# Will this change to a Trainium2 kernel pass its check?

The kernel runs 3 model parts in a row (tinystar, lstm, stablelm) on the 8 cores of one Trainium2 chip. It is written with Tile and Bass and kept as a source tree under src/, which a build step joins into one file. The check builds it, runs it in the instruction-level simulator with the race detector on, and compares the outputs with a reference. The source before the change passes.

## The change

~~~diff
--- a/src/common/norm.py
+++ b/src/common/norm.py
@@ -1,4 +1,3 @@
-from contextlib import nullcontext
 from src.common import moves
 from src.common.types import Act, Alu
 def stats(s, chunks, p, eps):
@@ -12,9 +11,8 @@
     s.dve.wait_self()
     s.dve.mark(nc.vector.tensor_scalar(p.rstd[:], p.mv[:, 1:2], eps, None, Alu.add))
     s.hand(s.dve, p.rstd, p.st, p.mv)
-def power(lanes, c, p, send=None):
-    with lanes.tc.issue_after(send.ins) if send is not None else nullcontext():
-        lanes.nc.gpsimd.tensor_tensor(p.rstd[:], p.rstd[:], c.minus_half[:], Alu.pow)
+def power(lanes, c, p):
+    lanes.nc.gpsimd.tensor_tensor(p.rstd[:], p.rstd[:], c.minus_half[:], Alu.pow)
 def centre(s, out, x, p):
     return s.dve.mark(s.lanes.nc.vector.tensor_scalar(out, x, p.mv[:, 0:1], p.rstd[:, 0:1], Alu.subtract, Alu.mult))
 def turn(s, c, bank, ps, tiles, ready):
--- a/src/duet.py
+++ b/src/duet.py
@@ -52,17 +52,26 @@
         return lambda s: self.decode.spread(s, g)
     def mixed(self, g):
         return lambda s: self.decode.mix(s, g)
+    def taken(self, half):
+        def piece(s):
+            self.decode.take(s, 2 * half)
+            self.decode.take(s, 2 * half + 1)
+            self.decode.new_weights(s, half)
+        return piece
+    def finished(self, half):
+        return lambda s: self.decode.finish(s, half)
     def pieces(self):
         low, high = (0, 1), (2, 3)
         return (
             (self.second_drive, self.pump(3), self.drive(1, low), self.turn(4)),
             (self.drive(1, high), self.own_inputs, self.columns, self.pump(3), self.drive(2, low), self.turn(2), self.decode.prepare),
             (self.product(0), self.drive(2, (2,)), self.first_rows, self.pump(2), self.drive(2, (3,)), self.turned_rows(0), self.turn(4)),
-            (self.statistics, self.pump(3), self.drive(3, low + high), self.turn(2)),
+            (self.pump(3), self.drive(3, low + high), self.turn(2)),
             (self.own_columns, self.pump(3), self.qkv(0), self.qkv(1), self.rotate),
-            (self.pump(3), self.queries, self.product(1), self.scores(0), self.scores(1), self.turned_rows(1), self.rows(0)),
-            (self.pump(3), self.rows(1), self.scores(2), self.scores(3), self.weigh(0), self.weigh(1), self.rows(2, 3), self.spread(0), self.spread(1)),
-            (self.pump(4), self.qkv(2), self.mixed(0), self.weigh(2), self.weigh(3), self.mixed(1), self.spread(2), self.spread(3), self.product(2)),
+            (self.pump(3), self.queries, self.product(1), self.scores(0), self.turned_rows(1), self.rows(0)),
+            (self.pump(3), self.scores(1), self.scores(2), self.rows(1), self.weigh(0), self.weigh(1), self.rows(2), self.spread(0), self.spread(1)),
+            (self.pump(4), self.scores(3), self.rows(3), self.weigh(2), self.weigh(3), self.qkv(2), self.mixed(0), self.mixed(1), self.spread(2),
+             self.taken(0), self.spread(3), self.finished(0), self.mixed(2), self.mixed(3), self.product(2)),
         )
     def sends(self):
         ls, sl, gather = self.ls, self.sl, self.exchange.gather
@@ -79,44 +88,30 @@
             load.small(s, self.ins, sl, self.vectors)
             self.keys.turn(s, 6)
         for n, (pieces, sends) in enumerate(zip(self.pieces(), self.sends())):
-            steps.run(lanes, arena, c, ls, n, self.exchange, pieces, sends)
             if n == 3:
-                norm.power(lanes, c, sl, self.exchange.cc.last_trigger)
+                steps.run(lanes, arena, c, ls, n, self.exchange, pieces, sends, (self.statistics,), lambda: norm.power(lanes, c, sl))
                 with Section(lanes, "centre") as s:
                     heads.turned(s, arena, c, sl)
-        self.mix()
+            else:
+                steps.run(lanes, arena, c, ls, n, self.exchange, pieces, sends)
+        with Section(lanes, "mix") as s:
+            self.taken(1)(s)
+            self.finished(1)(s)
+            self.turned_rows(2)(s)
         for half in range(2):
             self.exchange.gather(sl.mixall[half][:].rearrange("p r u b -> p r (u b)"), sl.mixt[half][:].rearrange("p u b -> p (u b)"))
+        output.run(lanes, arena, sl, 0)
+        with Section(lanes, "rows") as s:
+            self.product(3)(s)
+            self.turned_rows(3)(s)
+            s.sp.wait(s.act, s.act.n)
         self.exchange.to_first(*(outputs.rows(ls, i) for i in range(2, 4)))
+        output.run(lanes, arena, sl, 1)
         outputs.store_tokens()
         for i in range(1, 4):
             outputs.store_rows(i)
-        with Section(lanes, "warm") as s:
-            warm(s, arena, 0, self.c.ident[:], sl.w[2][:, 0:2, :], 5)
-            s.done(s.pe, sl.w[2], self.c.ident)
-        last = []
-        for half in range(2):
-            output.run(lanes, arena, sl, half)
-            rows = slice(half * 64, half * 64 + 64)
-            last.append((sl.y2all[half][rows], sl.y2[half][rows], lambda r, half=half, rows=rows: sl.y2all[half][rows, r, :]))
-        self.exchange.to_first(*last)
+        self.exchange.to_first(*((sl.y2all[half][rows], sl.y2[half][rows], lambda r, half=half, rows=rows: sl.y2all[half][rows, r, :])
+                                 for half, rows in enumerate((slice(0, 64), slice(64, 128)))))
         for half in range(2):
             outputs.store_last(sl.y2all[half], half)
-    def mix(self):
-        d = self.decode
-        with Section(self.lanes, "mix") as s:
-            d.take(s, 0)
-            d.take(s, 1)
-            d.new_weights(s, 0)
-            d.mix(s, 2)
-            d.finish(s, 0)
-            d.mix(s, 3)
-            self.turned_rows(2)(s)
-            d.take(s, 2)
-            d.take(s, 3)
-            d.new_weights(s, 1)
-            d.finish(s, 1)
-            self.product(3)(s)
-            self.turned_rows(3)(s)
-            s.sp.wait(s.dve, s.dve.n)
 
--- a/src/lstm/steps.py
+++ b/src/lstm/steps.py
@@ -1,7 +1,7 @@
 from src.common.order import Section
 from src.common.warm import warm
 from src.lstm import cell
-def run(lanes, arena, c, p, n, exchange, pieces, after):
+def run(lanes, arena, c, p, n, exchange, pieces, after, ahead=(), power=None):
     i, t = divmod(n, 2)
     with Section(lanes, f"step{n}") as s:
         s.early(s.pe, arena.pairs[i % 2])
@@ -19,10 +19,14 @@
             state = p.state[(n - 1) // 2]
             most, ready = cell.back(s, arena, p, i, t, state[:, (n - 1) % 2])
             s.hand(s.pe, state)
+        for piece in ahead:
+            piece(s)
         cell.advance(s, arena, p, i, t, most, ready)
         s.sp.wait(s.dve, s.dve.n)
         for piece in pieces:
             piece(s)
+    if power:
+        power()
     exchange.gather(p.state[i][:, t], p.send[t][:])
     for piece in after:
         piece()
~~~

## Review

The diff rewrites the pieces table and the tail of the run in src/duet.py, moving take, new_weights and finish of the decode object for half 0, and its last two mix calls, into step 7. Which helper functions do those pieces name, and in what order did the old source issue them?

~~~text
$ cat -n src/duet.py | sed -n '1,80p'
1	from src.common import norm
2	from src.common.order import Section
3	from src.common.types import Act
4	from src.common.warm import warm
5	from src.lstm import cell, project, start, steps
6	from src.stablelm import attend, heads, load, output
7	class Duet:
8	    def __init__(self, lanes, arena, c, ls, sl, keys, stream, exchange, ins, vectors):
9	        self.lanes, self.arena, self.c, self.ls, self.sl, self.stream, self.exchange = lanes, arena, c, ls, sl, stream, exchange
10	        self.keys, self.decode = keys, attend.Decode(lanes.nc, arena, c, sl)
11	        self.own, self.vectors, self.ins = lanes.dma(), vectors, ins
12	    def turn(self, n):
13	        return lambda s: self.keys.turn(s, n)
14	    def pump(self, n):
15	        return lambda s: self.stream.pump(s, n)
16	    def drive(self, i, quarters, step=(0, 1)):
17	        return lambda s: cell.drive(s, self.arena, self.c, self.ls, i, quarters, step)
18	    def second_drive(self, s):
19	        self.drive(0, range(4), (1,))(s)
20	    def columns(self, s):
21	        load.columns(s, self.arena, self.c, self.sl, 4)
22	    def warm(self, n):
23	        def piece(s):
24	            warm(s, self.arena, 5, self.c.ident[:], self.ls.w_back[:, 0, :], n)
25	            s.done(s.pe, self.c.ident)
26	        return piece
27	    def own_inputs(self, s):
28	        project.own_columns(s, self.c, self.ls, s.dve)
29	    def product(self, i):
30	        return lambda s: project.product(s, self.arena, self.c, self.ls, i, 7)
31	    def turned_rows(self, i):
32	        return lambda s: project.turned(s, self.arena, self.c, self.ls, i, 7)
33	    def first_rows(self, s):
34	        project.first_rows(s, self.arena, self.c, self.ls, 6)
35	    def statistics(self, s):
36	        heads.statistics(s, self.sl)
37	    def own_columns(self, s):
38	        load.own_input(s, self.c, self.sl, self.own)
39	    def qkv(self, part):
40	        return lambda s: heads.project(s, self.arena, self.c, self.sl, part)
41	    def rotate(self, s):
42	        heads.rotate(s, self.sl)
43	    def queries(self, s):
44	        heads.spread(s, self.arena, self.c, self.sl, self.decode)
45	    def scores(self, g):
46	        return lambda s: self.decode.scores(s, g)
47	    def rows(self, *groups):
48	        return lambda s: self.decode.rows(s, *groups)
49	    def weigh(self, g):
50	        return lambda s: self.decode.weigh(s, g)
51	    def spread(self, g):
52	        return lambda s: self.decode.spread(s, g)
53	    def mixed(self, g):
54	        return lambda s: self.decode.mix(s, g)
55	    def pieces(self):
56	        low, high = (0, 1), (2, 3)
57	        return (
58	            (self.second_drive, self.pump(3), self.drive(1, low), self.turn(4)),
59	            (self.drive(1, high), self.own_inputs, self.columns, self.pump(3), self.drive(2, low), self.turn(2), self.decode.prepare),
60	            (self.product(0), self.drive(2, (2,)), self.first_rows, self.pump(2), self.drive(2, (3,)), self.turned_rows(0), self.turn(4)),
61	            (self.statistics, self.pump(3), self.drive(3, low + high), self.turn(2)),
62	            (self.own_columns, self.pump(3), self.qkv(0), self.qkv(1), self.rotate),
63	            (self.pump(3), self.queries, self.product(1), self.scores(0), self.scores(1), self.turned_rows(1), self.rows(0)),
64	            (self.pump(3), self.rows(1), self.scores(2), self.scores(3), self.weigh(0), self.weigh(1), self.rows(2, 3), self.spread(0), self.spread(1)),
65	            (self.pump(4), self.qkv(2), self.mixed(0), self.weigh(2), self.weigh(3), self.mixed(1), self.spread(2), self.spread(3), self.product(2)),
66	        )
67	    def sends(self):
68	        ls, sl, gather = self.ls, self.sl, self.exchange.gather
69	        rows = lambda i: lambda: self.exchange.to_first(self.outputs.rows(ls, i))
70	        tokens, store = lambda: self.outputs.tokens(self.exchange, ls), self.outputs
71	        return ((), (), (lambda: gather(sl.x[:], ls.first[:]),), (), (rows(0),), (), (rows(1), lambda: store.store_rows(0)), (tokens,))
72	    def run(self, outputs):
73	        self.outputs = outputs
74	        lanes, arena, c, ls, sl = self.lanes, self.arena, self.c, self.ls, self.sl
75	        start.send_inputs(ls, self.exchange)
76	        with Section(lanes, "start_state") as s:
77	            start.start_state(s, arena, c, ls)
78	            c.table(s, Act.Exp)
79	            load.small(s, self.ins, sl, self.vectors)
80	            self.keys.turn(s, 6)
~~~

The table shows the pieces call attend.Decode methods, project.product and project.turned on arena bank 7, and heads.statistics. Since src/duet.py builds the decode object from attend, how do spread, take, new_weights, mix and finish place their banks in src/stablelm/attend.py?

~~~text
$ cat -n src/stablelm/attend.py | sed -n '65,144p'
65	        col = lambda i: p.stat[:, i, g:g + 1]
66	        self.follow(s, s.dve, "weighed", g)
67	        s.dve.mark(nc.vector.tensor_tensor(col(4), col(3), col(2), Alu.add))
68	        s.dve.wait_self()
69	        s.dve.mark(nc.vector.reciprocal(col(4), col(4)))
70	        s.dve.wait_self()
71	        s.dve.mark(nc.vector.tensor_scalar(p.weights[:, g, :], p.weights[:, g, :], col(4), None, Alu.mult))
72	        s.dve.mark(nc.vector.tensor_tensor(col(5), col(2), col(4), Alu.mult))
73	        s.dve.wait_self()
74	        s.dve.mark(nc.vector.transpose(p.back[:, g, :], p.weights[:, g, :]))
75	        s.dve.wait_self()
76	        src = p.back[:, g, :].rearrange("p (r s b) -> p r s b", r=2, s=2)
77	        out = p.px[g][:].rearrange("p r (h s) b -> p h r s b", s=2)
78	        s.act.wait(s.dve, s.dve.n)
79	        for h in range(HEADS):
80	            rows = slice(h * PER, (h + 1) * PER)
81	            moves.copy(s, s.dve if h < 2 else s.act, out[rows, h], src[rows])
82	        for lane in (s.act, s.dve):
83	            self.note(s, lane, "spread", g)
84	            s.done(lane, p.stat, p.weights, p.back, p.px[g])
85	    def mix(self, s, g):
86	        nc, p, bank = self.nc, self.p, MIX[g]
87	        s.claim(s.pe, bank)
88	        self.follow(s, s.pe, "spread", g)
89	        ps = self.arena.bank(bank)[:, 0:8 * PER]
90	        for b in range(g * PER, (g + 1) * PER):
91	            values, at = p.values[b // CHUNK], b % PER * 8
92	            s.arrived(s.pe, values)
93	            for pair in range(2):
94	                last = nc.tensor.matmul(ps[:, at:at + 8], lhsT=values[:, b % CHUNK, pair * P:(pair + 1) * P], rhs=p.px[g][:, pair, :, b % PER],
95	                                        start=at == 0 and pair == 0, stop=b % PER == PER - 1 and pair == 1, skip_group_check=True)
96	        s.pe.mark(last)
97	        self.note(s, s.pe, "mixed", g)
98	        s.done(s.pe, p.px[g], self.arena.pairs[bank // 2], *p.values[PARTS * g:PARTS * (g + 1)])
99	    def take(self, s, g):
100	        p, pair = self.p, self.arena.pairs[MIX[g] // 2]
101	        src = self.arena.bank(MIX[g])[:, 0:8 * PER].rearrange("p (b h s) -> p s h b", h=HEADS, s=2)
102	        for t, lane in enumerate((s.act, s.dve)):
103	            rows = slice(t * E, (t + 1) * E)
104	            self.follow(s, lane, "mixed", g)
105	            moves.copy(s, lane, p.m1[rows, :, g * PER:(g + 1) * PER], src[rows, t])
106	            self.note(s, lane, "taken", g)
107	            s.give(MIX[g], lane)
108	            s.done(lane, p.m1, pair)
109	    def new_weights(self, s, half):
110	        rows = slice(half * 64, half * 64 + 64)
111	        for g in (2 * half, 2 * half + 1):
112	            self.follow(s, s.dve, "spread", g)
113	        s.dve.wait_self()
114	        s.claim(s.pe, 6)
115	        s.give(6, s.dve, regroup(s, self.p, self.arena.bank(6), self.p.stat[:, 5, :], self.p.stat[:, 6, :], half, rows))
116	    def finish(self, s, half):
117	        nc, p = self.nc, self.p
118	        rows = slice(half * 64, half * 64 + 64)
119	        for g in (2 * half, 2 * half + 1):
120	            self.follow(s, s.pe, "taken", g)
121	        s.claim(s.pe, 2 + half)
122	        ps = self.arena.bank(2 + half)[rows, 0:OWN]
123	        for h in range(HEADS):
124	            last = nc.tensor.matmul(ps[:, h * E:(h + 1) * E], lhsT=p.m1[:, h, rows], rhs=p.stack[:], start=h == 0, stop=h == 3, skip_group_check=True)
125	        n = s.pe.mark(last)
126	        heads = lambda t: t.rearrange("p (h e) -> p h e", e=E)
127	        new = heads(p.qkv[rows, 2 * OWN:])
128	        s.claim(s.dve, "qkv")
129	        s.dve.wait_self()
130	        s.dve.mark(nc.vector.tensor_tensor(heads(p.mix32[rows, :]), new, p.stat[rows, 6, :].unsqueeze(2).to_broadcast([64, HEADS, E]), Alu.mult))
131	        s.dve.wait_self()
132	        s.dve.wait(s.pe, n)
133	        n = s.dve.mark(nc.vector.tensor_tensor(p.mixb[rows, :], p.mix32[rows, :], ps, Alu.add))
134	        s.claim(s.pe, 7)
135	        s.pe.wait(s.dve, n)
136	        out = self.arena.bank16(7)[:, 0:P]
137	        n = moves.turn(s, self.c, out, [p.mixb[rows, u * P:(u + 1) * P] for u in range(2)], rows)
138	        s.give(7, s.dve, moves.copy_after(s, s.dve, p.mixt[half][:].rearrange("p u b -> p (u b)"), out, (s.pe, n)))
139	        s.done(s.pe, p.m1, p.stack, p.mixb, self.c.ident, self.arena.pairs[1], self.arena.pairs[3])
140	        s.alone(self.c, s.dve, p.mixt[half])
141	        s.done(s.dve, p.mix32, p.mixb, p.stat, p.qkv, self.arena.pairs[1], self.arena.pairs[3])
~~~

Lines 99-141 show take copying MIX banks into p.m1 on act and dve, and finish claiming banks 2 + half and 7 and claiming qkv on dve. The values of MIX, who writes scores and rows, and what follow and note do are unread. What do lines 1-64 of the same file set for them?

~~~text
$ cat -n src/stablelm/attend.py | sed -n '1,64p'
1	from src.common import moves
2	from src.common.types import P, Act, Alu, Axis
3	from src.stablelm.config import CHUNK, E, HEADS, OWN, PARTS, PER, SCALE
4	from src.stablelm.heads import regroup
5	SCORES = MIX = (4, 5, 0, 1)
6	class Decode:
7	    def __init__(self, nc, arena, c, p):
8	        self.nc, self.arena, self.c, self.p = nc, arena, c, p
9	        self.counts = {}
10	    def note(self, s, lane, *key):
11	        self.counts.setdefault((s, *key), []).append((lane, lane.n))
12	    def follow(self, s, lane, *key):
13	        for other, n in self.counts.get((s, *key), ()):
14	            lane.wait(other, n)
15	    def prepare(self, s):
16	        for t in (self.p.qx, *self.p.px):
17	            s.dve.mark(self.nc.vector.memset(t[:], 0.0))
18	        s.done(s.dve, self.p.qx, *self.p.px)
19	    def scores(self, s, g):
20	        nc, p, bank = self.nc, self.p, SCORES[g]
21	        s.claim(s.pe, bank)
22	        ps = self.arena.bank(bank)[:, 0:P].rearrange("p (h b) -> p h b", b=PER)
23	        for keys in p.keys[PARTS * g:PARTS * (g + 1)]:
24	            s.claim(s.pe, ("turned", keys.name))
25	        self.follow(s, s.pe, "queries")
26	        for b in range(g * PER, (g + 1) * PER):
27	            keys = p.keys[b // CHUNK]
28	            for t in range(2):
29	                last = nc.tensor.matmul(ps[:, :, b % PER], lhsT=keys[:, b % CHUNK, :, t], rhs=p.qx[:, t, :, b], start=b % PER + t == 0,
30	                                        stop=b % PER + t == PER, skip_group_check=True)
31	        s.pe.mark(last)
32	        self.note(s, s.pe, "scored", g)
33	        for keys in p.keys[PARTS * g:PARTS * (g + 1)]:
34	            s.give(keys.name, s.pe)
35	        s.done(s.pe, p.qx, self.arena.pairs[bank // 2], *p.keys[PARTS * g:PARTS * (g + 1)])
36	    def turned_scores(self, g):
37	        return self.arena.bank(SCORES[g])[:, P:2 * P]
38	    def rows(self, s, *groups):
39	        p, counts = self.p, []
40	        for g in groups:
41	            self.follow(s, s.act, "scored", g)
42	            counts.append(moves.copy(s, s.act, p.scores[:, g, :], self.arena.bank(SCORES[g])[:, 0:P]))
43	            s.done(s.act, p.scores, self.arena.pairs[SCORES[g] // 2])
44	        for g, n in zip(groups, counts):
45	            s.pe.wait(s.act, n)
46	            s.pe.mark(self.nc.tensor.transpose(self.turned_scores(g), p.scores[:, g, :], self.c.ident32[:]))
47	            self.note(s, s.pe, "rows", g)
48	            s.done(s.pe, p.scores, self.arena.pairs[SCORES[g] // 2], self.c.ident32)
49	    def weigh(self, s, g):
50	        nc, p, pair = self.nc, self.p, self.arena.pairs[SCORES[g] // 2]
51	        col = lambda i: p.stat[:, i, g:g + 1]
52	        self.follow(s, s.dve, "rows", g)
53	        s.dve.mark(nc.vector.reduce_max(col(1), self.turned_scores(g), axis=Axis.X))
54	        s.dve.wait_self()
55	        n = s.dve.mark(nc.vector.tensor_scalar(col(1), col(1), col(0), -SCALE, Alu.max, Alu.mult))
56	        s.act.wait(s.dve, n)
57	        s.act.mark(nc.scalar.activation(p.weights[:, g, :], self.turned_scores(g), Act.Exp, bias=col(1), scale=SCALE, accum_out=col(3)))
58	        s.act.mark(nc.scalar.activation(col(2), col(0), Act.Exp, bias=col(1), scale=SCALE))
59	        s.give(SCORES[g], s.act)
60	        self.note(s, s.act, "weighed", g)
61	        s.done(s.dve, p.stat, pair)
62	        s.done(s.act, p.stat, p.weights, pair)
63	    def spread(self, s, g):
64	        nc, p = self.nc, self.p
~~~

Lines 10-14 key note and follow by the section, so counts from one section are invisible in another, and lines 5 and 120-138 put banks 2, 3 and 7 beside MIX banks 4, 5, 0 and 1. Where in src/ are done and hand, and who claims or gives which bank?

~~~text
$ grep -rnE '\.(claim|give|alone|early)\(|def (hand|done|arrived)\(' src
src/tinystar/project.py:35:        s.claim(s.pe, 2 + n)
src/tinystar/project.py:46:            s.give(2 + n, lane)
src/tinystar/ffn.py:79:            s.alone(c, lane, p.ht)
src/tinystar/attend.py:37:        self.claim(bank, *([bank + 1] if m > 1 else []))
src/tinystar/attend.py:58:        self.claim(3)
src/tinystar/attend.py:70:        self.claim(bank)
src/tinystar/attend.py:91:            self.claim(bank)
src/tinystar/attend.py:112:        self.claim(3)
src/common/norm.py:21:    s.claim(s.pe, bank)
src/common/warm.py:2:    s.claim(s.pe, bank)
src/common/stream.py:17:            s.give(t.name, s.pe)
src/common/stream.py:40:            s.claim(s.sp, *load.names)
src/common/order.py:42:    def done(self, lane, *tensors):
src/common/order.py:45:    def hand(self, lane, *tensors, skip=0):
src/common/order.py:58:    def arrived(self, lane, tensor):
src/lstm/project.py:14:    s.claim(s.pe, bank)
src/lstm/project.py:19:    s.claim(s.act, "yt read")
src/lstm/project.py:24:    s.give(bank, s.act)
src/lstm/project.py:25:    s.give("yt", s.act, n)
src/lstm/project.py:30:    s.claim(s.pe, bank, "yt")
src/lstm/project.py:32:    s.give("yt read", s.pe, n)
src/lstm/project.py:33:    s.give(bank, s.act, moves.copy_after(s, s.act, p.y1[i][:].rearrange("p t u -> p (t u)"), ps, (s.pe, n)))
src/lstm/project.py:39:    s.claim(s.pe, bank, "yt")
src/lstm/project.py:41:    s.give(bank, s.dve, moves.copy_after(s, s.dve, p.first[:], ps, (s.pe, n)))
src/lstm/cell.py:12:    s.claim(s.pe, ("gates", i % 2))
src/lstm/cell.py:32:    s.give(p.w_back.name, s.pe)
src/lstm/cell.py:49:    s.give(("gates", i % 2), s.act, out)
src/lstm/steps.py:7:        s.early(s.pe, arena.pairs[i % 2])
src/stablelm/output.py:9:        s.early(s.pe, arena.pairs[1])
src/stablelm/attend.py:21:        s.claim(s.pe, bank)
src/stablelm/attend.py:24:            s.claim(s.pe, ("turned", keys.name))
src/stablelm/attend.py:34:            s.give(keys.name, s.pe)
src/stablelm/attend.py:59:        s.give(SCORES[g], s.act)
src/stablelm/attend.py:87:        s.claim(s.pe, bank)
src/stablelm/attend.py:107:            s.give(MIX[g], lane)
src/stablelm/attend.py:114:        s.claim(s.pe, 6)
src/stablelm/attend.py:115:        s.give(6, s.dve, regroup(s, self.p, self.arena.bank(6), self.p.stat[:, 5, :], self.p.stat[:, 6, :], half, rows))
src/stablelm/attend.py:121:        s.claim(s.pe, 2 + half)
src/stablelm/attend.py:128:        s.claim(s.dve, "qkv")
src/stablelm/attend.py:134:        s.claim(s.pe, 7)
(55 lines in all)
~~~

The grep gives src/common/order.py as the home of done and hand, and shows claims of 7, yt and qkv. Printed lines do not show how claims clear between sections. What do early, done, hand, claim, give and the section entry and exit of src/common/order.py actually wait on?

~~~text
$ cat -n src/common/order.py | sed -n '1,80p'
1	class Lane:
2	    def __init__(self, engine, sem):
3	        self.engine, self.sem, self.n, self.seen = engine, sem, 0, {}
4	    def mark(self, inst, by=1):
5	        inst.then_inc(self.sem, by)
6	        self.n += by
7	        return self.n
8	    def wait(self, other, n):
9	        if n > self.seen.get(other, 0):
10	            self.engine.wait_ge(other.sem, n)
11	            self.seen[other] = n
12	    def wait_self(self):
13	        self.wait(self, self.n)
14	class Lanes:
15	    def __init__(self, tc, dmas):
16	        nc = tc.nc
17	        self.tc, self.nc = tc, nc
18	        self.spare = [tc.alloc_semaphore(f"dma{i}") for i in range(dmas)]
19	        self.pe = Lane(nc.tensor, tc.alloc_semaphore("lane_pe"))
20	        self.act = Lane(nc.scalar, tc.alloc_semaphore("lane_act"))
21	        self.dve = Lane(nc.vector, tc.alloc_semaphore("lane_dve"))
22	        self.pool = Lane(nc.gpsimd, tc.alloc_semaphore("lane_pool"))
23	        self.sp = Lane(nc.sync, None)
24	        self.dmas = []
25	    def dma(self):
26	        lane = Lane(None, self.spare.pop(0))
27	        self.dmas.append(lane)
28	        return lane
29	class Section:
30	    def __init__(self, lanes, name):
31	        self.lanes, self.name, self.keys, self.credits, self.arrivals = lanes, name, {}, {}, {}
32	        self.ends, self.hands, self.banks = {}, [], {}
33	        self.pe, self.act, self.dve, self.pool, self.sp = lanes.pe, lanes.act, lanes.dve, lanes.pool, lanes.sp
34	    def _all(self):
35	        return [self.pe, self.act, self.dve, self.pool, self.sp, *self.lanes.dmas]
36	    def __enter__(self):
37	        for lane in self._all():
38	            lane.n, lane.seen = 0, {}
39	        self.guard = self.lanes.tc.tile_critical(name=self.name, done=self.keys)
40	        self.guard.__enter__()
41	        return self
42	    def done(self, lane, *tensors):
43	        self.banks.update({(lane, t.name): (lane.n, t) for t in tensors if t.name.startswith("banks")})
44	        self.ends.setdefault(lane, {}).update((t.name, t) for t in tensors if not t.name.startswith("banks"))
45	    def hand(self, lane, *tensors, skip=0):
46	        self.hands.append((lane, lane.n + skip, tensors))
47	    def alone(self, c, lane, *tensors):
48	        self.hand(lane, *tensors)
49	        lane.mark(lane.engine.copy(c.spark[:], c.minus_half[:]) if lane is self.act else lane.engine.engine_nop())
50	    def early(self, lane, *tensors):
51	        lane.engine.clobber_nop([lane.engine.lower_ap(t[:]) for t in tensors])
52	    def give(self, what, lane, n=None):
53	        self.credits.setdefault(what, []).append((lane, lane.n if n is None else n))
54	    def claim(self, lane, *what):
55	        for one in what:
56	            for other, n in self.credits.pop(one, ()):
57	                lane.wait(other, n)
58	    def arrived(self, lane, tensor):
59	        for dma, n in self.arrivals.get(tensor.name, ()):
60	            lane.wait(dma, n)
61	    def load(self, lane, out, in_, *tensors, engine=None, run=None):
62	        cap = {"max_dma_last_dim": run} if run else {}
63	        n = lane.mark((engine or self.lanes.nc.sync).dma_start(out=out, in_=in_, **cap), 16)
64	        if tensors:
65	            self.done(lane, *tensors)
66	        return n
67	    def __exit__(self, *args):
68	        if args[0] is None:
69	            for (lane, _), (n, bank) in self.banks.items():
70	                self.keys.setdefault((lane.sem, n), []).append(bank[:])
71	            for lane, n, tensors in self.hands:
72	                self.keys.setdefault((lane.sem, min(n, lane.n)), []).extend(t[:] for t in tensors)
73	            for lane in self._all():
74	                if lane.n:
75	                    self.keys.setdefault((lane.sem, lane.n), []).extend(t[:] for t in self.ends.get(lane, {}).values())
76	        return self.guard.__exit__(*args)
~~~

src/common/order.py lines 50-57 and 67-75 show claim waiting only on credits given in the same section, and each section publishing bank and tile ends by lane. product and turned share yt through credits in src/lstm/project.py. Which tiles do they write, and does product(3) in its own section depend on a credit?

~~~text
$ cat -n src/lstm/project.py | sed -n '1,45p'
1	import concourse.bass as bass
2	from src.common import moves
3	from src.common.types import P, Act
4	from src.lstm.config import AHEAD, FT, KT, PER, SEQS
5	def own_columns(s, c, p, lane):
6	    for i, n in enumerate(AHEAD):
7	        src = p.xt[i][:].rearrange("p r (n f b) -> p n f r b", f=FT, b=PER)[:, :, bass.ds(c.pid % FT, 1)]
8	        out = p.xown[:, i:i + n, :].rearrange("p n (f r b) -> p n f r b", f=1, r=8)
9	        lane.mark((s.lanes.nc.scalar.copy if lane is s.act else s.lanes.nc.vector.tensor_copy)(out, src))
10	    s.done(lane, p.xown, *p.xt)
11	def product(s, arena, c, p, i, bank):
12	    nc = s.lanes.nc
13	    ps = arena.bank(bank)[:, 0:2 * SEQS]
14	    s.claim(s.pe, bank)
15	    for k in range(KT):
16	        nc.tensor.matmul(ps, lhsT=p.w_own[:, k, :], rhs=p.state[i][:, :, k, :], start=k == 0, stop=False)
17	    last = nc.tensor.matmul(ps, lhsT=c.ident[:], rhs=p.xown[:, 2 * i:2 * i + 2, :], start=False, stop=True)
18	    s.act.wait(s.pe, s.pe.mark(last))
19	    s.claim(s.act, "yt read")
20	    for t in range(2):
21	        out, src = p.yt[:, t, :].rearrange("p (b r) -> p r b", r=8), ps[:, t * SEQS:(t + 1) * SEQS].rearrange("p (r b) -> p r b", r=8)
22	        last = nc.scalar.activation(out, src, Act.Identity, bias=p.b_own[:, 0:1])
23	    n = s.act.mark(last)
24	    s.give(bank, s.act)
25	    s.give("yt", s.act, n)
26	    s.done(s.pe, p.w_own, p.state[i], p.xown, c.ident, arena.pairs[bank // 2])
27	    s.done(s.act, p.yt, p.b_own, arena.pairs[bank // 2])
28	def turned(s, arena, c, p, i, bank):
29	    ps = arena.bank16(bank)[0:SEQS, 0:2 * P]
30	    s.claim(s.pe, bank, "yt")
31	    n = moves.turn(s, c, ps, [p.yt[:, t, :] for t in range(2)])
32	    s.give("yt read", s.pe, n)
33	    s.give(bank, s.act, moves.copy_after(s, s.act, p.y1[i][:].rearrange("p t u -> p (t u)"), ps, (s.pe, n)))
34	    s.done(s.pe, p.yt, c.ident, arena.pairs[bank // 2])
35	    s.hand(s.act, p.y1[i])
36	    s.done(s.act, arena.pairs[bank // 2])
37	def first_rows(s, arena, c, p, bank):
38	    ps = arena.bank16(bank)[:, 0:P]
39	    s.claim(s.pe, bank, "yt")
40	    n = moves.turn(s, c, ps, [p.yt[:].rearrange("p t b -> p (t b)")[:, 0:P]])
41	    s.give(bank, s.dve, moves.copy_after(s, s.dve, p.first[:], ps, (s.pe, n)))
42	    s.done(s.pe, p.yt)
43	    s.hand(s.dve, p.first)
~~~

Lines 11-36 of src/lstm/project.py show product and turned ordered by bank and yt credits, with nothing before product(3) in its section. The grep showed src/common/stream.py claiming load.names at line 40 on sp, while the diff puts scores(1) and scores(3) behind one more pump. How does pump guard the memory it refills?

~~~text
$ cat -n src/common/stream.py | sed -n '1,60p'
1	RING = 10
2	RUN, LONG = 512, 1536
3	def split(out, in_, n):
4	    return [(out[:, i:i + n], in_[:, i:i + n]) for i in range(0, out.shape[1], n)]
5	class Load:
6	    def __init__(self, tensor, *copies, run=None):
7	        self.tensor, self.copies, self.names, self.run = tensor, copies, [tensor.name], run
8	    def over(self, *tensors):
9	        self.names += [t.name for t in tensors]
10	        return self
11	class Slots:
12	    def __init__(self, tensors):
13	        self.tensors, self.put, self.got = tensors, 0, 0
14	    def free(self, s, *tensors):
15	        s.hand(s.pe, *tensors)
16	        for t in tensors:
17	            s.give(t.name, s.pe)
18	    def load(self, view, run=RUN):
19	        self.put += 1
20	        t = self.tensors[(self.put - 1) % len(self.tensors)]
21	        return Load(t, *split(t[:], view, 1 if run == RUN else 2), run=run)
22	    def halves(self, low, high, run=RUN):
23	        load, n = self.load(low), 1 if run == RUN else 2
24	        half = load.tensor.shape[0] // 2
25	        return Load(load.tensor, *split(load.tensor[0:half], low, n), *split(load.tensor[half:], high, n), run=run)
26	    def take(self):
27	        self.got += 1
28	        return self.tensors[(self.got - 1) % len(self.tensors)]
29	class Stream:
30	    def __init__(self, lanes):
31	        self.lanes = lanes
32	        self.rings = [lanes.dma() for i in range(RING)]
33	        self.loads, self.sent = [], 0
34	    def add(self, loads):
35	        self.loads += loads
36	    def pump(self, s, n=1):
37	        for load in self.loads[self.sent:self.sent + n]:
38	            lane = self.rings[self.sent % RING]
39	            s.sp.wait(lane, lane.n)
40	            s.claim(s.sp, *load.names)
41	            for out, in_ in load.copies:
42	                s.load(lane, out, in_, run=load.run)
43	            s.hand(lane, load.tensor)
44	            s.arrivals.setdefault(load.tensor.name, []).append((lane, lane.n))
45	            self.sent += 1
~~~

Lines 36-45 of src/common/stream.py make pump wait for credits already given in the section under load.names, so a later scores would not be covered by one. Which Load, over and stream.add lines, and which placements of values and mixt, does src/stablelm hold?

~~~text
$ grep -rnE '\.over\(|stream\.add|\bLoad\(|values|p\.keys|mixt|mixall|yt\b|m1\b|y2all|"qkv"|sl\.qkv|xown|swap' src/stablelm
src/stablelm/output.py:11:            last = nc.tensor.matmul(ps, lhsT=p.mixall[half][:, k // 2, k % 2, :], rhs=p.w_o[:, k, :], start=k == 0, stop=k == KT - 1)
src/stablelm/output.py:14:        s.dve.mark(nc.vector.tensor_tensor(p.y2[half][rows, :], p.xown[rows, :], ps, Alu.add))
src/stablelm/output.py:15:        s.done(s.pe, p.w_o, p.mixall[half], arena.pairs[1])
src/stablelm/output.py:16:        s.done(s.dve, p.y2[half], p.xown, arena.pairs[1])
src/stablelm/plan.py:23:        self.values = [arena.region(name, skip=skip).take(f"sl_v{i}", [P, CHUNK, RUN], BF16) for i, (name, skip) in enumerate(places)]
src/stablelm/plan.py:26:        self.xown = early.take("sl_xown", [P, OWN], BF16)
src/stablelm/plan.py:39:        self.y2all = [late.take(f"sl_y2all{i}", [P, 8, OWN], BF16) for i in range(2)]
src/stablelm/plan.py:49:        self.m1 = late.take("sl_m1", [P, HEADS, P], BF16)
src/stablelm/plan.py:52:        self.mixt = [late.take(f"sl_mixt{i}", [P, 2, P // 2], BF16) for i in range(2)]
src/stablelm/plan.py:55:        self.mixall = [late.take(f"sl_mixall{i}", [P, 8, 2, P // 2], BF16) for i in range(2)]
src/stablelm/attend.py:23:        for keys in p.keys[PARTS * g:PARTS * (g + 1)]:
src/stablelm/attend.py:27:            keys = p.keys[b // CHUNK]
src/stablelm/attend.py:33:        for keys in p.keys[PARTS * g:PARTS * (g + 1)]:
src/stablelm/attend.py:35:        s.done(s.pe, p.qx, self.arena.pairs[bank // 2], *p.keys[PARTS * g:PARTS * (g + 1)])
src/stablelm/attend.py:91:            values, at = p.values[b // CHUNK], b % PER * 8
src/stablelm/attend.py:92:            s.arrived(s.pe, values)
src/stablelm/attend.py:94:                last = nc.tensor.matmul(ps[:, at:at + 8], lhsT=values[:, b % CHUNK, pair * P:(pair + 1) * P], rhs=p.px[g][:, pair, :, b % PER],
src/stablelm/attend.py:98:        s.done(s.pe, p.px[g], self.arena.pairs[bank // 2], *p.values[PARTS * g:PARTS * (g + 1)])
src/stablelm/attend.py:105:            moves.copy(s, lane, p.m1[rows, :, g * PER:(g + 1) * PER], src[rows, t])
src/stablelm/attend.py:108:            s.done(lane, p.m1, pair)
src/stablelm/attend.py:124:            last = nc.tensor.matmul(ps[:, h * E:(h + 1) * E], lhsT=p.m1[:, h, rows], rhs=p.stack[:], start=h == 0, stop=h == 3, skip_group_check=True)
src/stablelm/attend.py:128:        s.claim(s.dve, "qkv")
src/stablelm/attend.py:138:        s.give(7, s.dve, moves.copy_after(s, s.dve, p.mixt[half][:].rearrange("p u b -> p (u b)"), out, (s.pe, n)))
src/stablelm/attend.py:139:        s.done(s.pe, p.m1, p.stack, p.mixb, self.c.ident, self.arena.pairs[1], self.arena.pairs[3])
src/stablelm/attend.py:140:        s.alone(self.c, s.dve, p.mixt[half])
src/stablelm/load.py:35:    return [Load(t, *copies(t[:], view(CHUNK * i))) for i, t in enumerate(tensors)]
src/stablelm/load.py:39:    return [[Load(t, *split(t[:, ks], view(name, ks), 4)) for ks in halves] for t, name in zip((*p.w, p.w_o), "qkvo")]
src/stablelm/load.py:42:    s.load(lane, p.xown[:], src.rearrange("b q n -> b (q n)"), p.xown, p.x)
src/stablelm/heads.py:42:    s.give("qkv", lane)
src/stablelm/heads.py:50:    s.claim(s.dve, "qkv")
src/stablelm/heads.py:66:def regroup(s, p, ps, values, out, picks, rows=slice(0, P)):
src/stablelm/heads.py:71:    wide = values[:, first:first + cols].unsqueeze(2).to_broadcast([P, cols, PER])
src/stablelm/keys.py:10:            raw, keys = self.p.raw[i], self.p.keys[i]
~~~

The grep shows src/stablelm/plan.py taking the values in regions named by places at line 23, and m1 and mixt from late at lines 49 and 52; no over in that folder. Which regions hold values, px, m1 and mixt, and what else lies in those regions when step 7 writes them?

~~~text
$ cat -n src/stablelm/plan.py | sed -n '1,62p'
1	from src.common.types import BF16, F32, P
2	from src.stablelm.config import BATCH, CHUNK, GROUPS, HALF, HEADS, KT, OWN, PER, ROT, RUN
3	KB = 1024
4	VALUES = (("ring", 45 * KB), ("ring", 18 * KB), ("ring", 27 * KB), ("ring", 36 * KB), ("raw", 0), ("ring", 0), ("keys", 0), ("keys", 8 * KB))
5	class Plan:
6	    def __init__(self, arena):
7	        const = arena.region("const", skip=14 * KB + 512)
8	        self.rows = const.take("sl_rows", [2 * KT, P], BF16)
9	        self.vec = const.take("sl_vec", [P, 2 * KT], F32)
10	        self.bias = const.take("sl_bias", [P, 3 * OWN], BF16)
11	        self.cs16 = const.take("sl_cs16", [P, 4, ROT], BF16)
12	        self.cs = const.take("sl_cs", [P, 4, ROT], F32)
13	        self.stack = const.take("sl_stack", [P, OWN // HEADS], BF16)
14	        self.place = const.take("sl_place", [P, PER], F32)
15	        self.quarter = const.take("sl_quarter", [P, GROUPS], F32)
16	        self.w = [arena.region("ring", skip=skip * KB).take(f"sl_w{n}", [P, KT, OWN], BF16) for n, skip in (("q", 0), ("k", 9), ("v", 54))]
17	        self.w_o = arena.region("ring", skip=9 * KB).take("sl_w_o", [P, KT, OWN], BF16)
18	        keys = arena.region("keys")
19	        self.keys = [keys.take(f"sl_k{i}", [P, CHUNK, P, 2], BF16) for i in range(BATCH // CHUNK)]
20	        keys = arena.region("keys", skip=P)
21	        self.raw = [keys.take(f"sl_raw{i}", [P, CHUNK, RUN], BF16) for i in range(BATCH // CHUNK)]
22	        places = [(name, skip + at) for name, skip in VALUES for at in (0, 4 * KB)]
23	        self.values = [arena.region(name, skip=skip).take(f"sl_v{i}", [P, CHUNK, RUN], BF16) for i, (name, skip) in enumerate(places)]
24	        early = arena.region("act")
25	        self.x = early.take("sl_x", [P, 8, P], BF16)
26	        self.xown = early.take("sl_xown", [P, OWN], BF16)
27	        self.st = early.take("sl_st", [P, 2, 6], F32)
28	        self.mv = early.take("sl_mv", [P, 2], F32)
29	        self.rstd = early.take("sl_rstd", [P, 1], F32)
30	        self.stat = early.take("sl_stat", [P, 8, GROUPS], F32)
31	        self.ht = arena.region("act", skip=26112).take("sl_ht", [P, KT, P], BF16)
32	        early = arena.region("act", skip=26112 + 4 * KB)
33	        self.qkv = early.take("sl_qkv", [P, 3 * OWN], F32)
34	        self.rot = early.take("sl_rot", [P, 2, 8 * 2 * ROT], F32)
35	        self.qd = early.take("sl_qd", [P, OWN], BF16)
36	        self.qx = early.take("sl_qx", [P, 2, HEADS, BATCH], BF16)
37	        assert early.at <= arena.region("act", skip=36 * KB).at
38	        late = arena.region("act", skip=8 * KB)
39	        self.y2all = [late.take(f"sl_y2all{i}", [P, 8, OWN], BF16) for i in range(2)]
40	        self.xn = arena.region("act", skip=43904).take("sl_xn", [P, HALF], BF16)
41	        dead = arena.region("const", skip=2 * KB)
42	        self.scores = dead.take("sl_scores", [P, GROUPS, P], F32)
43	        self.back = dead.take("sl_back", [P, GROUPS, P], BF16)
44	        self.weights = dead.take("sl_weights", [P, GROUPS, P], BF16)
45	        self.px = [dead.take(f"sl_px{g}", [P, 2, 8, PER], BF16) for g in range(GROUPS)]
46	        self.conv = dead.take("sl_conv", [P, 2, P], F32)
47	        assert dead.at <= arena.region("const", skip=11 * KB).at
48	        late = arena.region("act", skip=16 * KB)
49	        self.m1 = late.take("sl_m1", [P, HEADS, P], BF16)
50	        self.mix32 = late.take("sl_mix32", [P, OWN], F32)
51	        self.mixb = late.take("sl_mixb", [P, OWN], BF16)
52	        self.mixt = [late.take(f"sl_mixt{i}", [P, 2, P // 2], BF16) for i in range(2)]
53	        self.y2 = [late.take(f"sl_y2{i}", [P, OWN], BF16) for i in range(2)]
54	        late = arena.region("act", skip=3 * KB)
55	        self.mixall = [late.take(f"sl_mixall{i}", [P, 8, 2, P // 2], BF16) for i in range(2)]
~~~

src/stablelm/plan.py lines 48-53 put m1, mix32, mixb and mixt in act from skip 16 KB; lines 4 and 22 send the last values to keys at 0, 4, 8 and 12 KB, and px and back lie in const. Those lines show no LSTM tiles. The diff now writes m1 in step 7, so which LSTM tiles from src/lstm lie in act near 16 KB?

~~~text
$ cat -n src/lstm/plan.py | sed -n '1,50p'
1	from src.common.types import BF16, F32, P
2	from src.lstm.config import AHEAD, FT, HID, KT, PER, SEQS, STEPS
3	class Plan:
4	    def inputs(self, n, k):
5	        src = self.xt[0] if n == 0 else self.xt[1]
6	        return src[:].rearrange("p r (n f b) -> p n f r b", f=FT, b=PER)[:, max(n - 1, 0), k]
7	    def __init__(self, arena):
8	        early = arena.region("act", skip=3072)
9	        self.xt = [early.take(f"ls_xt{i}", [P, 8, n * FT * PER], BF16) for i, n in enumerate(AHEAD)]
10	        act = arena.region("act", skip=12 * 1024)
11	        self.state = [act.take(f"ls_state{i}", [P, 2, KT, SEQS], BF16) for i in range(4)]
12	        h0t = act.at
13	        self.h0t = act.take("ls_h0t", [P, KT, SEQS], BF16)
14	        self.xown = arena.place("ls_xown", [P, STEPS, SEQS], BF16, h0t)
15	        act = arena.region("act", skip=36 * 1024)
16	        self.send = [act.take(f"ls_send{i}", [P, SEQS], BF16) for i in range(2)]
17	        self.cell = [act.take(f"ls_cell{i}", [P, SEQS], F32) for i in range(2)]
18	        self.gate = act.take("ls_gate", [P, 4, SEQS], F32)
19	        self.prod = act.take("ls_prod", [P, 2, SEQS], F32)
20	        self.xsend = act.take("ls_xsend", [P, STEPS, FT, PER], BF16)
21	        self.yt = act.take("ls_yt", [P, 2, SEQS], BF16)
22	        self.y1 = [act.take(f"ls_y1{i}", [SEQS, 2, P], BF16) for i in range(4)]
23	        self.y0 = arena.region("act", skip=46080).take("y0", [P, FT * P], BF16)
24	        const = arena.region("const", skip=11 * 1024)
25	        self.w_own = const.take("ls_w_own", [P, KT, P], BF16)
26	        self.b_in = const.take("ls_b_in", [P, 4 * P], BF16)
27	        self.b_own = const.take("ls_b_own", [P, 1], F32)
28	        raw = arena.region("raw")
29	        self.w_in = raw.take("ls_w_in", [P, KT, 4 * P], BF16)
30	        self.w_back = raw.take("ls_w_back", [P, KT, 4 * P], BF16)
31	        keys = arena.region("keys", skip=60 * 1024 + P)
32	        self.h0 = [keys.take(f"ls_h0{i}", [SEQS, HID // 2], BF16) for i in range(2)]
33	        late = arena.region("ring", skip=62 * 1024)
34	        self.c0 = late.take("ls_c0", [SEQS, P], BF16)
35	        self.b_row = late.take("ls_b_row", [1, P], BF16)
36	        self.first = late.take("ls_first", [P, P], BF16)
~~~

src/lstm/plan.py lines 10-11 place four states from act skip 12 KB, beside the mixb and mixt at skip 16 KB plus m1 and mix32. Step 7 now runs finished(0) before product(2), which reads state[2]. Which values have KT, SEQS, OWN, HEADS and P, and which file defines region, take and place?

~~~text
$ grep -rnE '^ *([A-Z0-9_]+, )*(KT|SEQS|HID|OWN|HEADS|P|E|GROUPS|PER|BATCH|STEPS|CORES)\b[A-Z0-9_, ]* = |def (region|take|place|bank)\(|class Arena' src
src/tinystar/config.py:2:TOKENS, D, HEADS, E, FFN = 1024, 768, 12, 64, 3072
src/tinystar/config.py:3:KT = D // 128
src/tinystar/config.py:11:GROUPS, PER = 3, 4
src/common/arena.py:15:    def take(self, name, shape, dtype):
src/common/arena.py:23:class Arena:
src/common/arena.py:29:    def place(self, name, shape, dtype, at):
src/common/arena.py:31:    def region(self, name, skip=0):
src/common/arena.py:34:    def bank(self, i, n=1):
src/common/stream.py:26:    def take(self):
src/common/types.py:4:CORES = 8
src/common/types.py:5:P = 128
src/common/types.py:6:GROUPS = [list(range(CORES))]
src/lstm/config.py:1:STEPS, SEQS, HID = 8, 96, 1024
src/lstm/config.py:2:KT = HID // 128
src/lstm/config.py:4:FIRST_I, PER = 32, 12
src/build.py:181:    def place(name):
src/stablelm/config.py:1:BATCH, D, HEADS, E, PAST = 128, 2048, 4, 64, 128
src/stablelm/config.py:3:KT = D // 128
src/stablelm/config.py:4:OWN = HEADS * E
src/stablelm/config.py:6:GROUPS, PER = 4, 32
src/stablelm/attend.py:99:    def take(self, s, g):
~~~

P is 128, KT is HID // 128 = 1024 // 128 = 8, SEQS 96, OWN = HEADS * E = 4 * 64 = 256. A state takes 2 * 8 * 96 * 2 = 3072 bytes, so state[2] starts at 12288 + 2 * 3072 = 18432; mixb starts at 16384 + 4 * 128 * 2 + 256 * 4 = 18432. Does src/common/arena.py place both as plain addresses, without padding?

~~~text
$ cat -n src/common/arena.py | sed -n '1,50p'
1	from src.common.types import BF16, F32, P, U8
2	KB = 1024
3	SIZES = {F32: 4, BF16: 2, U8: 1}
4	REGIONS = {
5	    "const": (0, 17 * KB),
6	    "act": (17 * KB, 47616),
7	    "ring": (17 * KB + 47616, 63 * KB),
8	    "raw": (80 * KB + 47616, 16 * KB),
9	    "keys": (96 * KB + 47616, 64 * KB + 128),
10	}
11	END = 160 * KB + 47616 + 128
12	class Region:
13	    def __init__(self, arena, name, start, size):
14	        self.arena, self.name, self.at, self.end = arena, name, start, start + size
15	    def take(self, name, shape, dtype):
16	        size = SIZES[dtype]
17	        for n in shape[1:]:
18	            size *= n
19	        at = self.at
20	        self.at += -(-size // 32) * 32
21	        assert self.at <= self.end, f"{name} ends {self.at - self.end} bytes behind region {self.name}"
22	        return self.arena.place(name, shape, dtype, at)
23	class Arena:
24	    def __init__(self, nc):
25	        self.nc = nc
26	        self.base = -(-nc.sbuf_base // 32) * 32
27	        self.slab = nc.alloc_sbuf_tensor("arena", [P, END + 32], U8)
28	        self.pairs = [nc.alloc_psum_tensor(f"banks{2 * i}{2 * i + 1}", [P, 1024], F32) for i in range(4)]
29	    def place(self, name, shape, dtype, at):
30	        return self.nc.alloc_sbuf_tensor_at(name, list(shape), dtype, offset=self.base + at)
31	    def region(self, name, skip=0):
32	        start, size = REGIONS[name]
33	        return Region(self, name, start + skip, size - skip)
34	    def bank(self, i, n=1):
35	        first = i % 2 * 512
36	        return self.pairs[i // 2][:, first:first + 512 * n]
37	    def bank16(self, i, n=1):
38	        return self.bank(i, n).bitcast(BF16)
~~~

src/common/arena.py lines 15-30 place each tile at a plain address, rounded to 32 bytes, so state[2] and mixb both start at act offset 18432. The printed lines answer the placement question: the tiles overlap. What remains is the simulator's own treatment of the late read. Does the check report product(2) reading bytes of mixb and mixt[0]?

## Verdict

1. The change moves take, new_weights and finish for half 0 into step 7, ahead of product(2), the last piece there.
2. Memory, fires: KT is 8 and SEQS 96, so each state takes 2*8*96*2 = 3072 bytes from act 12288 (src/lstm/plan.py:10-11). state[2] is 18432 to 21504. From 16384 (src/stablelm/plan.py:48-52), m1 takes 1024, mix32 1024, so mixb starts at 18432, and mixt[0] follows at 18944. src/common/arena.py:15-30 adds no padding beyond 32 bytes.
3. Before, product(2) ended step 7 and finish ran in the later mix section. Now finish(0) writes mixb and mixt[0] (attend.py:133, 138), then product(2) reads state[2] (project.py:16).
4. Race on those bytes, closed: PE waits for the mixb write (attend.py:135), and product(2) claims bank 7, credited after the mixt copy (attend.py:138, project.py:14). The read is ordered but comes too late.
5. m1 and mix32 cover 16384 to 18432, inside state[1] (15360 to 18432); product(1) reads it in step 5, an earlier section.
6. Values in keys at 0 to 16 KB overlap group 0's keys, scored in step 5; the delayed groups' keys lie beyond.
7. Open: power before the gather, the output sections' banks and Tile's section ordering. Step 3 weighs most. The simulator likely reports bytes owned by another tensor rather than only wrong values.

Forecast: bad read.

## The check

~~~text
tile_stack_tinystar_lstm_stablelm.py: 35 modules, 1679 lines
E   concourse.bass_interp.WorkerFailure: Worker process crashed during simulation: 1 (exit code 1), 2 (exit code 1), 3 (exit code 1), 4 (exit code 1), 5 (exit code 1), 6 (exit code 1), 7 (exit code 1), 8 (exit code 1)
E   Worker 1 raised RuntimeError: Attempt to read data for sbuf tensor timed_kernel/ls_state2_147 (id: 60) accessed memory that's potentially conflicting with
E     - timed_kernel/sl_mixb_258 (debug: Some(OpDebugInfo(OpDebugInfoData { op_name: None, tensorizer_id: None, filename: Some("tile_stack_tinystar_lstm_stablelm.py"), lineno: Some(40), bass_funcname: Some("common_arena__Arena.place"), kernel_name: Some("test_tile_stack_tinystar_lstm_stablelm:timed_kernel"), 
E    [len(self.mem_ids) = 185]
E   caused by RuntimeError: in instruction I-4743: OpDebugInfo(OpDebugInfoData { op_name: None, tensorizer_id: None, filename: Some("tile_stack_tinystar_lstm_stablelm.py"), lineno: Some(385), bass_funcname: Some("lstm_project__product"), kernel_name: Some("test_tile_stack_tinystar_lstm_stablelm:timed_kernel"), 
E   (The other workers' errors are in this exception's `raised`, and on stderr.)
1 failed
~~~

## Finding the cause

The check answered the question: PE instruction I-4743 of product reads ls_state2 bytes last written through sl_mixb, so the late read fires. The message names the overlap; piece order in src/duet.py is to be repaired. Which lines of src/ use product, finished and state?

~~~text
$ grep -rnE 'product\(|finished\(|taken\(|\.state\[|\.mixb|\.mix32|sl_mixb|ls_state' src
src/duet.py:29:    def product(self, i):
src/duet.py:30:        return lambda s: project.product(s, self.arena, self.c, self.ls, i, 7)
src/duet.py:55:    def taken(self, half):
src/duet.py:61:    def finished(self, half):
src/duet.py:68:            (self.product(0), self.drive(2, (2,)), self.first_rows, self.pump(2), self.drive(2, (3,)), self.turned_rows(0), self.turn(4)),
src/duet.py:71:            (self.pump(3), self.queries, self.product(1), self.scores(0), self.turned_rows(1), self.rows(0)),
src/duet.py:74:             self.taken(0), self.spread(3), self.finished(0), self.mixed(2), self.mixed(3), self.product(2)),
src/duet.py:98:            self.taken(1)(s)
src/duet.py:99:            self.finished(1)(s)
src/duet.py:105:            self.product(3)(s)
src/lstm/project.py:11:def product(s, arena, c, p, i, bank):
src/lstm/project.py:16:        nc.tensor.matmul(ps, lhsT=p.w_own[:, k, :], rhs=p.state[i][:, :, k, :], start=k == 0, stop=False)
src/lstm/project.py:26:    s.done(s.pe, p.w_own, p.state[i], p.xown, c.ident, arena.pairs[bank // 2])
src/lstm/plan.py:11:        self.state = [act.take(f"ls_state{i}", [P, 2, KT, SEQS], BF16) for i in range(4)]
src/lstm/steps.py:19:            state = p.state[(n - 1) // 2]
src/lstm/steps.py:30:    exchange.gather(p.state[i][:, t], p.send[t][:])
src/stablelm/plan.py:50:        self.mix32 = late.take("sl_mix32", [P, OWN], F32)
src/stablelm/plan.py:51:        self.mixb = late.take("sl_mixb", [P, OWN], BF16)
src/stablelm/attend.py:130:        s.dve.mark(nc.vector.tensor_tensor(heads(p.mix32[rows, :]), new, p.stat[rows, 6, :].unsqueeze(2).to_broadcast([64, HEADS, E]), Alu.mult))
src/stablelm/attend.py:133:        n = s.dve.mark(nc.vector.tensor_tensor(p.mixb[rows, :], p.mix32[rows, :], ps, Alu.add))
src/stablelm/attend.py:137:        n = moves.turn(s, self.c, out, [p.mixb[rows, u * P:(u + 1) * P] for u in range(2)], rows)
src/stablelm/attend.py:139:        s.done(s.pe, p.m1, p.stack, p.mixb, self.c.ident, self.arena.pairs[1], self.arena.pairs[3])
src/stablelm/attend.py:141:        s.done(s.dve, p.mix32, p.mixb, p.stat, p.qkv, self.arena.pairs[1], self.arena.pairs[3])
~~~

The printed lines do not yet show which bank qkv(2) uses; new_weights passes bank 6 to regroup (src/stablelm/attend.py lines 114-115), and finish claims qkv on dve and bank 7 on PE. The diff places qkv(2) ahead of mixed(0) in step 7, through heads.project. Which banks and credits does src/stablelm/heads.py use there, so that product(2) can safely stand before finished(0)?

~~~text
$ cat -n src/stablelm/heads.py | sed -n '1,80p'
1	from src.common import moves, norm
2	from src.common.types import P, Alu, Axis
3	from src.stablelm.config import BATCH, E, EPS, GROUPS, HEADS, KT, OWN, PER, ROT
4	TURNED = (range(0, 5), range(5, 8))
5	def twice(h):
6	    return (*TURNED[h], *(8 + k for k in TURNED[h]))
7	def halves(p):
8	    x = p.x[:].rearrange("b r n -> b (r n)")
9	    return [x[:, h * 512:(h + 1) * 512] for h in range(2)]
10	def statistics(s, p):
11	    norm.stats(s, halves(p), p, EPS)
12	    s.hand(s.dve, p.x)
13	def turned(s, arena, c, p):
14	    ready = [norm.centre(s, p.xn[:, h * 512:(h + 1) * 512], x, p) for h, x in enumerate(halves(p))]
15	    s.done(s.dve, p.mv, p.rstd, p.xn, p.x)
16	    for h, lane in enumerate((s.dve, s.act)):
17	        n = norm.turn(s, c, 6 + h, arena.bank16(6 + h), [p.xn[:, k * P:(k + 1) * P] for k in TURNED[h]], max(ready))
18	        lane.wait(s.pe, n)
19	        scaled(s, lane, arena, p, h)
20	    s.done(s.pe, p.xn, c.ident, arena.pairs[3])
21	def scaled(s, lane, arena, p, h):
22	    ps = arena.bank16(6 + h)
23	    for k in twice(h):
24	        i = k % 8 - TURNED[h][0]
25	        norm.scale(s, lane, p.ht[:, k, :], ps[:, i * P:(i + 1) * P], p.vec[:, k:k + 1], p.vec[:, KT + k:KT + k + 1])
26	    s.give(6 + h, lane)
27	    s.give(("ht", h), lane)
28	    s.done(lane, p.ht, p.vec, arena.pairs[3])
29	def project(s, arena, c, p, n):
30	    nc = s.lanes.nc
31	    bank, cols = 6 + n % 2, slice(n * OWN, (n + 1) * OWN)
32	    s.claim(s.pe, bank)
33	    ps = arena.bank(bank)[:, 0:OWN]
34	    for h in range(2):
35	        s.claim(s.pe, ("ht", h))
36	        for k in twice(h):
37	            nc.tensor.matmul(ps, lhsT=p.ht[:, k, :], rhs=p.w[n][:, k, :], start=k == 0, stop=False)
38	    k = s.pe.mark(nc.tensor.matmul(ps, lhsT=c.ones[:, 0:P], rhs=p.bias[:, cols], start=False, stop=True))
39	    s.give(p.w[n].name, s.pe, k)
40	    lane = s.dve if n % 2 else s.act
41	    s.give(bank, lane, moves.copy_after(s, lane, p.qkv[:, cols], ps, (s.pe, k)))
42	    s.give("qkv", lane)
43	    s.hand(s.pe, p.ht)
44	    s.done(s.pe, p.w[n], p.bias, c.ones, arena.pairs[3])
45	    s.done(lane, p.qkv, arena.pairs[3])
46	def rotate(s, p):
47	    nc = s.lanes.nc
48	    x = p.qkv[:, 0:2 * OWN].rearrange("p (h t r) -> p h t r", h=2 * HEADS, r=ROT)[:, :, 0:2, :]
49	    a, b = (p.rot[:, i, :].rearrange("p (h t r) -> p h t r", t=2, r=ROT) for i in range(2))
50	    s.claim(s.dve, "qkv")
51	    s.dve.wait_self()
52	    s.dve.mark(nc.vector.tensor_tensor(a, x, p.cs[:, 0:2, :].unsqueeze(1).to_broadcast([P, 2 * HEADS, 2, ROT]), Alu.mult))
53	    for t in range(2):
54	        one = p.cs[:, 2 + t:3 + t, :].to_broadcast([P, 2 * HEADS, ROT])
55	        s.dve.mark(nc.vector.tensor_tensor(b[:, :, t, :], x[:, :, 1 - t, :], one, Alu.mult))
56	    s.dve.wait_self()
57	    n = s.dve.mark(nc.vector.tensor_tensor(x, a, b, Alu.add))
58	    s.dve.wait_self()
59	    q, k = p.qkv[:, 0:OWN], p.qkv[:, OWN:2 * OWN]
60	    s.dve.mark(nc.vector.tensor_tensor(k, q, k, Alu.mult))
61	    s.dve.wait_self()
62	    s.dve.mark(nc.vector.tensor_reduce(p.stat[:, 7, :], k.rearrange("p (h e) -> p h e", e=E), axis=Axis.X, op=Alu.add))
63	    moves.copy_after(s, s.act, p.qd[:], q, (s.dve, n))
64	    s.done(s.dve, p.qkv, p.rot, p.cs, p.stat)
65	    s.done(s.act, p.qkv, p.qd)
66	def regroup(s, p, ps, values, out, picks, rows=slice(0, P)):
67	    nc, n = s.lanes.nc, rows.stop - rows.start
68	    spread = p.conv[:, picks, 0:n].rearrange("p (c j) -> p c j", j=PER)
69	    cols = n // PER
70	    first = rows.start // PER
71	    wide = values[:, first:first + cols].unsqueeze(2).to_broadcast([P, cols, PER])
72	    k = s.dve.mark(nc.vector.tensor_tensor(spread, wide, p.place[:].unsqueeze(1).to_broadcast([P, cols, PER]), Alu.mult))
73	    s.pe.wait(s.dve, k)
74	    k = s.pe.mark(nc.tensor.matmul(ps[rows, 0:GROUPS], lhsT=p.conv[:, picks, 0:n], rhs=p.quarter[:], start=True, stop=True))
75	    k = moves.copy_after(s, s.dve, out[rows], ps[rows, 0:GROUPS], (s.pe, k))
76	    s.done(s.pe, p.conv, p.quarter)
77	    s.done(s.dve, p.conv, p.place, p.stat)
78	    return k
79	def spread(s, arena, c, p, decode):
80	    ps = arena.bank16(6)[:, 0:2 * P]
~~~

The grep showed product(2) at the end of src/duet.py line 74, after finished(0), and steps.py line 30 filling a state by gather after its step. src/stablelm/heads.py lines 31-41 put qkv(2) in bank 6 with its credit, so bank 7 stays free for product(2). Does placing product(2) directly before finished(0) clear the conflicting read?

The message names ls_state2 read by PE in product, with bytes last written through sl_mixb. state[2] spans act offsets 12288 + 2 * 3072 = 18432 to 21504 (src/lstm/plan.py lines 10-11). mixb starts at 16384 + 1024 + 1024 = 18432 (src/stablelm/plan.py lines 48-51), with mixt[0] after it. The change moved finished(0) into step 7 ahead of product(2) (src/duet.py line 74). DVE therefore writes mixb at src/stablelm/attend.py line 133, PE waits for it at line 135, and product(2) then reads state[2] at src/lstm/project.py line 16. Before the change finish ran in the mix section, after step 7. With product(2) first, DVE waits at attend.py line 132 for a later PE count, so the overwrite follows the read.

~~~diff
--- a/src/duet.py
+++ b/src/duet.py
@@ -71,7 +71,7 @@
             (self.pump(3), self.queries, self.product(1), self.scores(0), self.turned_rows(1), self.rows(0)),
             (self.pump(3), self.scores(1), self.scores(2), self.rows(1), self.weigh(0), self.weigh(1), self.rows(2), self.spread(0), self.spread(1)),
             (self.pump(4), self.scores(3), self.rows(3), self.weigh(2), self.weigh(3), self.qkv(2), self.mixed(0), self.mixed(1), self.spread(2),
-             self.taken(0), self.spread(3), self.finished(0), self.mixed(2), self.mixed(3), self.product(2)),
+             self.taken(0), self.spread(3), self.product(2), self.finished(0), self.mixed(2), self.mixed(3)),
         )
     def sends(self):
         ls, sl, gather = self.ls, self.sl, self.exchange.gather
~~~

The read of ls_state2 by product(2) now precedes the writes of mixb and mixt[0], and bank 7 passes from product(2) to finished(0) by its act credit. The check likely passes; the output sections and the early power were not fully read and remain a lesser risk.

~~~text
tile_stack_tinystar_lstm_stablelm.py: 35 modules, 1679 lines
Relative error of output 0 in the simulator: 4.565e-03
Relative error of output 1 in the simulator: 4.891e-03
Relative error of output 2 in the simulator: 5.973e-03
1 passed
~~~

## Why

By src/lstm/plan.py and src/stablelm/plan.py, ls_state2 and sl_mixb both start at act offset 18432. The change put finished(0) into step 7 of src/duet.py, ahead of product(2). PE waited for the DVE write of sl_mixb (src/stablelm/attend.py line 135) and read state[2] in product only afterwards: the read was ordered, but it came after the overwrite. The failing run names ls_state2, sl_mixb and lstm_project__product, and a patch that only moved product(2) directly before finished(0) passed. The runs do not isolate sl_mixt0, which also lies inside ls_state2.

In these runs the check failed when finish for half 0 wrote mixb before product(2) read state[2], and passed when that read came first, as it also does in the source before the change.

Read before the verdict: src/duet.py:1-80, src/stablelm/attend.py:65-144, src/stablelm/attend.py:1-64, src/common/order.py:1-80, src/lstm/project.py:1-45, src/common/stream.py:1-60, src/stablelm/plan.py:1-62, src/lstm/plan.py:1-50, src/common/arena.py:1-50.
